# Will this change to a Trainium2 kernel pass its check?

The kernel runs 4 model parts in a row (aimv2, gmlpb, mamba370, rnnt) on the 8 cores of one Trainium2 chip. It is written with Tile and Bass and kept as a source tree under src/, which a build step joins into one file. The check builds it, runs it in the instruction-level simulator with the race detector on, and compares the outputs with a reference. The source before the change passes.

## The change

~~~diff
--- a/src/aimv2/attend.py
+++ b/src/aimv2/attend.py
@@ -54,9 +54,9 @@
             last = nc.tensor.transpose(ps[:, 128 * t:128 * t + 128], k["mixn"][:, t, :], k["ident"][:])
         self.mix_free = k.pe(last)
         k.pe.hold(nc.vector, self.mix_free)
-        for blk, lo, cols, core, cores, off, w in CLASSES:
+        for blk, lo, cols, name, core, cores, off, w in CLASSES:
             if blk == b:
-                out, cells = k["send1"][:, core:core + cores, off:off + w], ps[:, lo:lo + cols]
+                out, cells = k[name][:, core:core + cores, off:off + w], ps[:, lo:lo + cols]
                 if w == A:
                     out, cells = out.rearrange("p c (i j) -> p c i j", i=STEPS), cells.rearrange("p (i c j) -> p c i j", i=STEPS, c=CORES)
                 else:
--- a/src/aimv2/attention.py
+++ b/src/aimv2/attention.py
@@ -42,9 +42,9 @@
             feed.take(PIECES[i])
         norm.run(between)
         own = own_rows(k, k.io[XT + 4])
-        k.pool.hold(nc.sync, k.pool(nc.gpsimd.memset(k["h0"][:], 0.0)))
+        k.pool.hold(nc.gpsimd, k.pool(nc.gpsimd.memset(k["h0"][:], 0.0)))
         rows = vectors.load(k, k.io[XT + 5])
-        k.stream.issue("gu5")
+        k.stream.issue("up4")
         feed.add(project(k, 0, 2, norm, k.bank[2], scaled[0]), project(k, 1, 2, norm, k.bank[3], scaled[1]))
         feed.drain()
         k.act.hold(nc.tensor)
@@ -58,7 +58,7 @@
         k.act.hold(nc.tensor)
         k.pe.hold(nc.gpsimd)
         permute(k)
-        k.stream.issue("down01")
+        k.stream.issue("down00")
         attend.weights(0, 0)
         for b in range(3):
             for g in range(3):
@@ -67,11 +67,12 @@
                 elif b < 2:
                     attend.weights(b + 1, 0)
                 if g == 0 and b:
-                    attend.place(b - 1)
+                    placed = attend.place(b - 1)
                 attend.products(b, g, lambda r: scores.step(1 + r % 2, b + 1))
             attend.normalize(b)
         end = attend.place(2)
-        finished(k, "send1", (k.dve, end))
+        finished(k, "send1a", (k.dve, placed))
+        finished(k, "send1b", (k.dve, end))
         finished(k, list(vectors.PLAN), (k.io[XT + 5], rows))
         finished(k, ["xo_0", "xo_1", "gm_0", "gm_1"], (k.io[XT + 4], own))
 
--- a/src/aimv2/config.py
+++ b/src/aimv2/config.py
@@ -6,7 +6,8 @@
 BLOCKS = [(0, 512), (512, 512), (1024, 256)]
 VTILES = [(0, 4), (4, 4), (8, 2)]
 GROUPS = [(0, 4), (4, 4), (8, 2)]
-CLASSES = [(0, 0, 480, 0, 8, 0, A), (0, 480, 32, 0, 8, A, B), (1, 0, 256, 0, 8, AB, C), (1, 256, 256, 0, 4, ABC, D), (2, 0, 256, 4, 4, ABC, D)]
+CLASSES = [(0, 0, 480, "send1a", 0, 8, 0, A), (0, 480, 32, "send1a", 0, 8, A, B), (1, 0, 256, "send1a", 0, 8, AB, C),
+           (1, 256, 256, "send1b", 0, 4, 0, D), (2, 0, 256, "send1b", 4, 4, 0, D)]
 GROUP_TOKENS = [(0, ABC), (ABC, D)]
 HID_GROUPS = [(0, 3), (3, 3), (6, 3), (9, 3), (12, 3), (15, 3), (18, 3), (21, 1)]
 
--- a/src/aimv2/dense.py
+++ b/src/aimv2/dense.py
@@ -2,25 +2,36 @@
 from src.aimv2.gate_up import gate_up
 from src.aimv2.project import norm, project
 from src.common.dims import ACT, GELU, LN_EXP, SILU
+from src.common.feed import warm
 from src.common.section import finished, section
 from src.gmlpb import dense_in
 from src.gmlpb.loads import constants
+from src.gmlpb.position import Turn
 from src.mamba370 import weights
-ISSUE = {1: "win0", 2: "down11", 3: "wout0", 5: "wzv", 6: "mwo00", 7: "mwo01"}
+ISSUE = {1: "win2", 2: "down10", 3: "down12", 5: "wout1", 6: "wpg", 7: "mwo00"}
 def dense(k):
     nc = k.nc
     with section(k, "aimv2_dense"):
         rows = constants(k, k.io[0])
         ready = k.act(nc.scalar.activation(k["hf"][:, 1:2], k["hdt"][:, 1:2], ACT.Exp))
         added, c = project(k)
-        k.stream.issue("win1")
+        k.stream.issue("down02")
+        turn = Turn(k)
+        turn.tiles(k.bank[4:6])
         ready = norm(k, added, c)
         nc.scalar.preload_act_table_set(SILU)
+        for _ in range(2):
+            copied = turn.copy(nc.scalar, k.act)
         ready = gate_up(k, ready, lambda g: k.stream.issue(ISSUE[g]) if g in ISSUE else None)
         nc.scalar.preload_act_table_set(LN_EXP)
+        copied[0].hold(nc.tensor, copied[1])
         ready = down_first(k, 0, k.bank[4], ready)
+        turn.tiles([k.bank[5], k.bank[7]])
+        warm(k, k.bank[3], 6)
         ready = dense_in.norm_in(k, ready, [k.bank[6]])
         nc.scalar.preload_act_table_set(GELU)
+        for _ in range(2):
+            copied = turn.copy(nc.scalar, k.act)
         k.io[0].hold(nc.tensor, rows)
         k.io[0].hold(nc.vector, rows)
         done = dense_in.second_half(k, ready, k.bank[0:3])
@@ -29,11 +40,17 @@
         ready = dense_in.rstd_second(k, c)
         send = dense_in.scale_second(k, ready)
         finished(k, "gvn", (k.dve, send))
-        finished(k, ["bank0", "bank1", "bank2"], (k.act, done[2]), (k.pe, k.pe.n))
         nc.scalar.preload_act_table_set(GELU)
         banks = [k.bank[b] for b in (3, 6, 7, 5)]
+        copied[0].hold(nc.tensor, copied[1])
         counts = dense_in.first_half(k, banks)
+        k.act.hold(nc.tensor, done[2])
+        turn.tiles(k.bank[0:3] + [k.bank[4]])
         dense_in.gelu_first(k, counts, banks)
-        weights.fold(k)
-        down_first(k, 1, k.bank[4])
+        for _ in range(4):
+            turned = turn.copy(nc.vector, k.dve)
+        finished(k, "wposT", turned, (k.act, copied[1]))
+        finished(k, ["bank0", "bank1", "bank2"], turned, (k.pe, k.pe.n))
+        weights.halves(k)
+        weights.fold(k, 0)
 
--- a/src/aimv2/loads.py
+++ b/src/aimv2/loads.py
@@ -19,14 +19,14 @@
     lane.dma(k.nc.sync.dma_start(out=k["wqkv"][:, :, i, :], in_=k.ins[f"aimv2_w_{'qkv'[i]}"].rearrange("(k p) n -> p k n", p=128)))
 def own_rows(k, lane):
     nc, x, g = k.nc, k.ins["aimv2_x"], k.ins["aimv2_g_m"]
-    pid = nc.sync.partition_id()
+    pid = nc.gpsimd.partition_id()
     abc, d = k["xo_0"], k["xo_1"]
-    lane.dma(nc.sync.dma_start(out=abc[0:A, :], in_=x[0:480, :].rearrange("(i r) f -> i r f", i=10)[:, bass.ds(pid * 6, 6), :]))
+    lane.dma(nc.gpsimd.dma_start(out=abc[0:A, :], in_=x[0:480, :].rearrange("(i r) f -> i r f", i=10)[:, bass.ds(pid * 6, 6), :]))
     for out, lo, hi, n in ((abc[A:AB, :], 480, 512, B), (abc[AB:ABC, :], 512, 768, C)):
-        lane.dma(nc.sync.dma_start(out=out, in_=x[lo:hi, :][bass.ds(pid * n, n), :]))
+        lane.dma(nc.gpsimd.dma_start(out=out, in_=x[lo:hi, :][bass.ds(pid * n, n), :]))
     for n in range(2):
-        lane.dma(nc.sync.dma_start(out=d[D * n:D * n + D, :], in_=x[768:1280, 512 * n:512 * n + 512][bass.ds(pid * D, D), :]))
-        lane.dma(nc.sync.dma_start(out=k["gm_1"][D * n:D * n + D, :], in_=g[512 * n:512 * n + 512].partition_broadcast(D)))
-    lane.dma(nc.sync.dma_start(out=k["gm_0"][:], in_=g.partition_broadcast(ABC)))
+        lane.dma(nc.gpsimd.dma_start(out=d[D * n:D * n + D, :], in_=x[768:1280, 512 * n:512 * n + 512][bass.ds(pid * D, D), :]))
+        lane.dma(nc.gpsimd.dma_start(out=k["gm_1"][D * n:D * n + D, :], in_=g[512 * n:512 * n + 512].partition_broadcast(D)))
+    lane.dma(nc.gpsimd.dma_start(out=k["gm_0"][:], in_=g.partition_broadcast(ABC)))
     return lane.n
 
--- a/src/aimv2/plan.py
+++ b/src/aimv2/plan.py
@@ -1,7 +1,7 @@
 from src.aimv2.config import DIM, T
 from src.common.arena import RECV
 from src.common.arena import WORK as W
-from src.common.dims import ABC, BF16, F32, OWN
+from src.common.dims import ABC, BF16, D, F32, OWN
 XT, XN, PT = 5, 4, 8
 PLAN = {
     "hT": (W, [128, 8, T], BF16),
@@ -21,11 +21,13 @@
     "nmb0": (W + 48128, [128, 512], BF16),
     "nmb1": (W + 49152, [128, 512], BF16),
     "mixn": (W + 50176, [128, 4, 128], BF16),
-    "send1": (W + 51200, [128, 8, OWN], BF16),
+    "send1a": (W + 51200, [128, 8, ABC], BF16),
+    "send1b": (W + 52736, [128, 8, D], BF16),
     "mx": (W + 53760, [128, 10, 4], F32),
     "nm": (W + 53920, [128, 10], F32),
     "rinv": (W + 53984, [128, 12], F32),
-    "recv1": (RECV, [128, 8, OWN], BF16),
+    "recv1a": (RECV, [128, 8, ABC], BF16),
+    "recv1b": (RECV + 1536, [128, 8, D], BF16),
     "x1_0": (W, [ABC, DIM], F32),
     "x1_1": (W + 4096, [128, 512], F32),
     "h2_0": (W + 6144, [ABC, DIM], BF16),
--- a/src/aimv2/project.py
+++ b/src/aimv2/project.py
@@ -2,19 +2,19 @@
 from src.common.flips import flip, flip_out
 from src.common.norms import rstd
 def project(k):
-    nc, pe, dve, recv = k.nc, k.pe, k.dve, k["recv1"]
+    nc, pe, dve = k.nc, k.pe, k.dve
     x0, x1 = k["x1_0"], k["x1_1"]
     out = []
     for n in range(2):
         for h in range(8):
             k.stream.ready(nc.tensor, f"wo{h // 4}")
-            last = nc.tensor.matmul(k.bank[n][0:ABC, :], recv[:, h, 0:ABC], k[f"wo{h // 4}"][:, h % 4, 512 * n:512 * n + 512], start=h == 0, stop=h == 7)
+            last = nc.tensor.matmul(k.bank[n][0:ABC, :], k["recv1a"][:, h, :], k[f"wo{h // 4}"][:, h % 4, 512 * n:512 * n + 512], start=h == 0, stop=h == 7)
         pe.hold(nc.vector, pe(last))
         cols = slice(512 * n, 512 * n + 512)
         out.append(dve(nc.vector.tensor_tensor(x0[:, cols], k.bank[n][0:ABC, :], k["xo_0"][:, cols], ALU.add)))
     for h in range(8):
         for n in range(2):
-            last = nc.tensor.matmul(k.bank[2][D * n:D * n + D, :], recv[:, h, ABC:ABC + D], k[f"wo{h // 4}"][:, h % 4, 512 * n:512 * n + 512], start=h == 0, stop=h == 7)
+            last = nc.tensor.matmul(k.bank[2][D * n:D * n + D, :], k["recv1b"][:, h, :], k[f"wo{h // 4}"][:, h % 4, 512 * n:512 * n + 512], start=h == 0, stop=h == 7)
     c = pe(last)
     for j in range(2):
         k.stream.release(f"wo{j}", pe, c)
--- a/src/common/arena.py
+++ b/src/common/arena.py
@@ -7,7 +7,8 @@
 WORK = 22 * KB
 RING = 86 * KB
 SLOT = 8 * KB
-SLOTS = 15
+SLOTS = 14
+EXTRA = RING + SLOT * SLOTS
 class Arena:
     def __init__(self, nc):
         self.nc = nc
--- a/src/common/exchange.py
+++ b/src/common/exchange.py
@@ -1,6 +1,9 @@
-def send(kit, out, src, pattern, rearrange=False):
-    with kit.tc.collective(replica_groups=[list(range(8))], shared_outs=[out], sems=1) as cc:
-        how = {"rearrange": pattern} if rearrange else {"repeat": pattern}
-        inc = cc.remote_dma_broadcast_einops(out, src, remote_sem=cc.sems[0], **how)
-        cc.wait_inc(cc.sems[0], inc, acquire=[out])
+def send(k, *moves):
+    with k.tc.collective(replica_groups=[list(range(8))], shared_outs=[m[0] for m in moves], sems=len(moves)) as cc:
+        counts = []
+        for sem, (out, src, pattern) in zip(cc.sems, moves):
+            how = "rearrange" if "S" in pattern.split("->")[0] else "repeat"
+            counts.append(cc.remote_dma_broadcast_einops(out, src, remote_sem=sem, **{how: pattern}))
+        for sem, count, (out, _, _) in zip(cc.sems, counts, moves):
+            cc.wait_inc(sem, count, acquire=[out])
 
--- a/src/common/outputs.py
+++ b/src/common/outputs.py
@@ -1,13 +1,12 @@
 from src.common import exchange
-from src.common.dims import A, AB, ABC, BF16, CORES, D, STEPS, rows_a
-def gather(k, name, src, shape):
-    g = k.nc.dram_tensor(name, [CORES, *shape], BF16)
-    exchange.send(k, g[:], src, "R p f -> S R p f")
-    return g
-def store(k, out, g, width, rows):
+from src.common.dims import A, AB, ABC, BF16, CORES, D, SEQ
+def gather(k, *sources):
+    out = [k.nc.dram_tensor(name, [CORES, *t.shape], BF16) for name, t in sources]
+    exchange.send(k, *[(g[:], t, "R p f -> S R p f") for g, (_, t) in zip(out, sources)])
+    return out
+def store(k, out, g, rows):
     start = k.nc.sync.dma_start
-    for c in range(CORES):
-        start(out=rows_a(out, width)[c], in_=g[c, 0:A, :].rearrange("(i j) f -> i j f", i=STEPS))
+    start(out=out[0:480, :].rearrange("(i c j) f -> c i (j f)", c=CORES, j=SEQ), in_=g[:, 0:A, :].rearrange("c (i j) f -> c i (j f)", j=SEQ))
     if rows >= AB:
         start(out=out[480:512, :].rearrange("(c r) f -> c r f", c=8), in_=g[:, A:AB, :])
     if rows >= ABC:
--- a/src/common/vectors.py
+++ b/src/common/vectors.py
@@ -18,7 +18,7 @@
     return k["cols"][:, FIRST[name]:FIRST[name] + n]
 def load(k, lane):
     nc, ins, rows = k.nc, k.ins, k["rows"]
-    start, pid = nc.sync.dma_start, nc.sync.partition_id()
+    start, pid = nc.gpsimd.dma_start, nc.gpsimd.partition_id()
     for name, lo in FIRST.items():
         if name != "taps":
             src = ins[name].rearrange("(k p) -> k p", p=128)
--- a/src/gmlpb/dense_out.py
+++ b/src/gmlpb/dense_out.py
@@ -1,6 +1,8 @@
+from src.aimv2.down import down_rest
 from src.common.dims import ABC, ALU
 from src.common.section import finished, section
 from src.mamba370.own import norm_in
+from src.mamba370.weights import tap_diagonals
 def dense_out(k):
     nc, pe, dve = k.nc, k.pe, k.dve
     with section(k, "gmlpb_out"):
@@ -16,9 +18,10 @@
         c = pe(nc.tensor.matmul(k.bank[5][0:ABC, :], k["ones"][row, 0:ABC], k["brow"][row, 0:512], start=False, stop=True))
         for h in range(2):
             k.stream.release(f"wout{h}", pe, c)
-        k.stream.issue("rdn1")
         pe.hold(nc.vector, c)
         c = dve(nc.vector.tensor_tensor(y[:], k.bank[5][0:ABC, :], k["y0_0"][:, 0:512], ALU.add))
         finished(k, "y1", (dve, c))
         finished(k, "send4", (dve, norm_in(k, c, k.bank[6])))
+        down_rest(k, k.bank[4])
+        tap_diagonals(k)
 
--- a/src/gmlpb/plan.py
+++ b/src/gmlpb/plan.py
@@ -1,9 +1,10 @@
-from src.common.arena import RECV
+from src.common.arena import EXTRA, RECV
 from src.common.arena import WORK as W
 from src.common.dims import ABC, BF16, CORES, F32
 from src.gmlpb.config import DIM, HALF, T
+WPP = [W + 12352, W + 13888, W + 16640, W + 18176, *(EXTRA + 1536 * i for i in range(4))]
 PLAN = {
-    **{f"wpp{i}": (W + 1536 * i, [ABC, CORES, ABC], BF16) for i in range(8)},
+    **{f"wpp{i}": (WPP[i], [ABC, CORES, ABC], BF16) for i in range(8)},
     "y1": (W + 15552, [ABC, DIM], BF16),
     "wposT": (W + 20480, [ABC, CORES, T], BF16),
     "gs": (W + 41728, [ABC, HALF], BF16),
--- a/src/gmlpb/position.py
+++ b/src/gmlpb/position.py
@@ -1,5 +1,4 @@
 from src.common.dims import A, AB, ABC, BF16
-from src.common.lanes import Ring
 def permute(k):
     g = k.nc.gpsimd
     for t in range(8):
@@ -12,16 +11,21 @@
         if t % 4 == 3:
             k.stream.release(name, k.pool, c)
     return c
-def turn(k):
-    nc, ring = k.nc, Ring([k.bank[6], k.bank[7]])
-    for t in range(8):
-        bank = ring.take(nc.tensor)
-        ps = bank[:].bitcast(BF16)[0:ABC, 0:768].rearrange("p (c t) -> p c t", c=8)
-        for c in range(8):
-            last = nc.tensor.transpose(ps[:, c], k[f"wpp{t}"][:, c, :], k["ident"][0:ABC, 0:ABC])
-        count = k.pe(last)
-        engine, lane = (nc.vector, k.dve) if t % 2 else (nc.scalar, k.act)
+class Turn:
+    def __init__(self, k):
+        self.k, self.done, self.open = k, 0, []
+    def tiles(self, banks):
+        k = self.k
+        for bank in banks:
+            ps, t = bank[:].bitcast(BF16)[0:ABC, 0:768].rearrange("p (c t) -> p c t", c=8), self.done
+            for c in range(8):
+                last = k.nc.tensor.transpose(ps[:, c], k[f"wpp{t}"][:, c, :], k["ident"][0:ABC, 0:ABC])
+            self.open.append((t, ps, k.pe(last)))
+            self.done += 1
+    def copy(self, engine, lane):
+        k = self.k
+        t, ps, count = self.open.pop(0)
         k.pe.hold(engine, count)
-        copy = engine.tensor_copy if t % 2 else engine.copy
-        ring.give((lane, lane(copy(k["wposT"][:, :, ABC * t:ABC * t + ABC], ps))))
+        copy = engine.copy if engine is k.nc.scalar else engine.tensor_copy
+        return lane, lane(copy(k["wposT"][:, :, ABC * t:ABC * t + ABC], ps))
 
--- a/src/gmlpb/spatial.py
+++ b/src/gmlpb/spatial.py
@@ -1,8 +1,8 @@
-from src.aimv2.down import down_rest
+from src.aimv2.down import down_first
 from src.common.dims import ABC
 from src.common.section import finished, section
 from src.gmlpb.config import TILE
-from src.mamba370.weights import tap_diagonals
+from src.mamba370.weights import fold
 def spatial(k):
     nc, pe = k.nc, k.pe
     with section(k, "gmlpb_spatial"):
@@ -22,7 +22,7 @@
         finished(k, "send3", copied[2], copied[3])
         for b in range(4):
             finished(k, f"bank{b}", (pe, pe.n), copied[b])
-        tap_diagonals(k)
-        down_rest(k, k.bank[4])
-        k.stream.issue("rup1")
+        down_first(k, 1, k.bank[4])
+        fold(k, 1)
+        fold(k, 2)
 
--- a/src/mamba370/plan.py
+++ b/src/mamba370/plan.py
@@ -10,7 +10,7 @@
     "mjunk": (W + 17920, [AB, 512], BF16),
     "send4": (W + 18944, [128, 4, AB], BF16),
     "mstats": (W + 64896, [128, 8], F32),
-    "recv4": (RECV + 8704, [128, 4, CORES, AB], BF16),
+    "recv4": (RECV + 8704, [128, CORES, 4, AB], BF16),
     "mhT": (W + 20480, [128, 4, T], BF16),
     "pre": (W + 24576, [128, 4, 516], BF16),
     "u": (W + 28704, [128, 4, T], BF16),
--- a/src/mamba370/project.py
+++ b/src/mamba370/project.py
@@ -7,8 +7,8 @@
     ready = []
     for t, (engine, lane) in enumerate(((nc.vector, k.dve), (nc.scalar, k.act), (nc.vector, k.dve), (nc.gpsimd, k.pool))):
         copy = engine.copy if engine is nc.scalar else engine.tensor_copy
-        ready.append((lane, lane(copy(hT[:, t, 0:480].rearrange("p (i c j) -> p i c j", i=STEPS, c=CORES), recv[:, t, :, 0:A].rearrange("p c (i j) -> p i c j", i=STEPS)))))
-    ready.append((k.dve, k.dve(nc.vector.tensor_copy(hT[:, :, 480:512].rearrange("p k (c j) -> p k c j", c=CORES), recv[:, :, :, A:AB]))))
+        ready.append((lane, lane(copy(hT[:, t, 0:480].rearrange("p (i c j) -> p i c j", i=STEPS, c=CORES), recv[:, :, t, 0:A].rearrange("p c (i j) -> p i c j", i=STEPS)))))
+    ready.append((k.dve, k.dve(nc.vector.tensor_copy(hT[:, :, 480:512].rearrange("p k (c j) -> p k c j", c=CORES), recv[:, :, :, A:AB].rearrange("p c k j -> p k c j")))))
     return ready
 class Project:
     def __init__(self, k, banks, conv_banks):
--- a/src/mamba370/sequence.py
+++ b/src/mamba370/sequence.py
@@ -11,6 +11,8 @@
         for lane, c in in_order(k):
             lane.hold(nc.tensor, c)
         ran = steps(k, p, k.bank[0])
+        k.pe.hold(nc.sync)
+        k.stream.issue("rdn1")
         nc.scalar.preload_act_table_set(EXP)
         p.tile(2, nc.scalar, k.act)
         p.tile(3, nc.vector, k.dve)
--- a/src/mamba370/weights.py
+++ b/src/mamba370/weights.py
@@ -1,32 +1,24 @@
 from src.common.dims import ALU
 from src.common.vectors import column
-from src.mamba370.config import Z
-def fold(k):
-    nc, dve, wf, cols, taps = k.nc, k.dve, k["wf"], column(k, "mamba370_g_a", 8), column(k, "taps", 16)
-    k.stream.ready(nc.vector, "wzv", "wpg")
+def halves(k):
+    taps = column(k, "taps", 16)
+    k.dve(k.nc.vector.tensor_scalar(taps, taps, 0.5, None, ALU.mult))
+    k.dve(k.nc.vector.tensor_scalar(k["ghalf"][:], column(k, "mamba370_g_a", 8)[:, 4:8], 0.5, None, ALU.mult))
+def fold(k, part):
+    nc, dve, wf, cols = k.nc, k.dve, k["wf"], column(k, "mamba370_g_a", 8)
+    name, src, n = ("wpg", k["wpg"], 260) if part == 2 else ("wzv", k["wzv"][:, part], 256)
+    k.stream.ready(nc.vector, name)
+    lo, g, half = 256 * part, k["ghalf"][:] if part == 0 else cols[:, 4:8], (0.5, ALU.mult) if part == 0 else (None,)
+    for kt in range(4):
+        last = nc.vector.tensor_scalar(wf[:, kt, lo:lo + n], src[:, kt, 0:n], cols[:, kt:kt + 1], half[0], ALU.mult, *half[1:])
+    dve(last)
     dve.hold(nc.vector)
-    parts = ((0, k["wzv"][:, 0], 256), (256, k["wzv"][:, 1], 256), (512, k["wpg"], 260))
-    for lo, src, n in parts:
-        for kt in range(4):
-            if lo == Z:
-                last = nc.vector.tensor_scalar(wf[:, kt, lo:lo + n], src[:, kt, 0:n], cols[:, kt:kt + 1], 0.5, ALU.mult, ALU.mult)
-            else:
-                last = nc.vector.tensor_scalar(wf[:, kt, lo:lo + n], src[:, kt, 0:n], cols[:, kt:kt + 1], None, ALU.mult)
-    dve(last)
-    dve(nc.vector.tensor_scalar(taps, taps, 0.5, None, ALU.mult))
-    half = dve(nc.vector.tensor_scalar(k["ghalf"][:], cols[:, 4:8], 0.5, None, ALU.mult))
-    dve.hold(nc.vector, half)
-    for lo, src, n in parts:
-        g = k["ghalf"][:] if lo == Z else cols[:, 4:8]
-        for kt in range(4):
-            last = nc.vector.scalar_tensor_tensor(wf[:, kt, lo:lo + n], src[:, kt + 4, 0:n], g[:, kt:kt + 1], wf[:, kt, lo:lo + n], ALU.mult, ALU.add)
-    c = dve(last)
-    for name in ("wzv", "wpg"):
-        k.stream.release(name, dve, c)
+    for kt in range(4):
+        last = nc.vector.scalar_tensor_tensor(wf[:, kt, lo:lo + n], src[:, kt + 4, 0:n], g[:, kt:kt + 1], wf[:, kt, lo:lo + n], ALU.mult, ALU.add)
+    k.stream.release(name, dve, dve(last), last=part > 0)
 def tap_diagonals(k):
     nc = k.nc
-    k.dve.hold(nc.gpsimd)
     for j in range(16):
-        last = nc.gpsimd.tensor_scalar(k["dtap"][:, j, :], k["ident"][:], column(k, "taps", 16)[:, j:j + 1], None, ALU.mult)
-    k.pool(last)
+        last = nc.vector.tensor_scalar(k["dtap"][:, j, :], k["ident"][:], column(k, "taps", 16)[:, j:j + 1], None, ALU.mult)
+    k.dve(last)
 
--- a/src/schedule.py
+++ b/src/schedule.py
@@ -5,7 +5,6 @@
 from src.common.dims import A, AB, ABC
 from src.common.section import section
 from src.gmlpb import loads as gmlpb_loads
-from src.gmlpb import position
 from src.gmlpb.dense_out import dense_out
 from src.gmlpb.spatial import spatial
 from src.mamba370 import loads as mamba_loads
@@ -18,22 +17,25 @@
     outs = k.outs
     consts.build(k)
     attention(k)
-    exchange.send(k, k["recv1"][:], k["send1"][:], "R e S t -> S e R t", rearrange=True)
-    with section(k, "gmlpb_position"):
-        position.turn(k)
+    turn = "R e S t -> S e R t"
+    exchange.send(k, (k["recv1a"][:], k["send1a"][:], turn), (k["recv1b"][:], k["send1b"][:], turn))
+    with section(k, "vectors"):
         vectors.turn(k, k.bank[4:6])
     dense(k)
-    exchange.send(k, k["recv2"][:], k["gvn"][:].rearrange("p (s f) -> p s f", s=8), "R t S f -> S t R f", rearrange=True)
+    exchange.send(k, (k["recv2"][:], k["gvn"][:].rearrange("p (s f) -> p s f", s=8), "R t S f -> S t R f"))
     spatial(k)
-    exchange.send(k, k["recv3"][:], k["send3"][:], "R f S q t -> S f R q t", rearrange=True)
+    exchange.send(k, (k["recv3"][:], k["send3"][:], "R f S q t -> S f R q t"))
     dense_out(k)
-    exchange.send(k, k["recv4"][:], k["send4"][:], "R p q l -> S p q R l")
+    exchange.send(k, (k["recv4"][:], k["send4"][:], "R p q l -> S p R q l"))
     sequence(k)
-    exchange.send(k, k["recv5"][:], k["send5"][:], "R p S f l -> S p R f l", rearrange=True)
+    exchange.send(k, (k["recv5"][:], k["send5"][:], "R p S f l -> S p R f l"))
     last(k)
-    outputs.store(k, outs[0], outputs.gather(k, "y0_first", k["y0_0"][:], [ABC, 1024]), 1024, ABC)
-    outputs.store_last(k, outs[0], outputs.gather(k, "y0_last", k["y0_1"][:], [128, 512]))
-    outputs.store(k, outs[1], outputs.gather(k, "y1_all", k["y1"][:], [ABC, 512]), 512, ABC)
-    outputs.store(k, outs[2], outputs.gather(k, "y2_all", k["y2"][:], [AB, 1024]), 1024, AB)
-    outputs.store(k, outs[3], outputs.gather(k, "y3_all", k["y3"][:], [A, 512]), 512, A)
+    first, rest, y1 = outputs.gather(k, ("y0_first", k["y0_0"][:]), ("y0_rest", k["y0_1"][:]), ("y1_all", k["y1"][:]))
+    outputs.store(k, outs[0], first, ABC)
+    outputs.store_last(k, outs[0], rest)
+    outputs.store(k, outs[1], y1, ABC)
+    y2, = outputs.gather(k, ("y2_all", k["y2"][:]))
+    outputs.store(k, outs[2], y2, AB)
+    y3, = outputs.gather(k, ("y3_all", k["y3"][:]))
+    outputs.store(k, outs[3], y3, A)
 
~~~

## Review

The diff moves the eight wpp tiles in src/gmlpb/plan.py to W + 12352, 13888, 16640, 18176 and to EXTRA, and delays their transposes into the dense section. This look, from that hunk, asks which tiles every plan places from W, RECV or a ring base, and at which offsets and shapes, so that sharers of those bytes can be named.

~~~text
$ grep -rnE '\((W|RECV|RING|EXTRA|WORK|KEEP)[ ,+]|\(W \+|\[.*(F32|BF16)\),?$' src
src/aimv2/plan.py:7:    "hT": (W, [128, 8, T], BF16),
src/aimv2/plan.py:8:    "wqkv": (W + 20480, [128, 8, 3, 128], BF16),
src/aimv2/plan.py:9:    "qT": (W + 26624, [128, T], BF16),
src/aimv2/plan.py:10:    "kT": (W + 29184, [128, T], BF16),
src/aimv2/plan.py:11:    "v": (W + 31744, [128, 10, 132], BF16),
src/aimv2/plan.py:12:    "garows": (W + 34400, [8, 128], BF16),
src/aimv2/plan.py:13:    "ga": (W + 34400 + 256, [128, 8], F32),
src/aimv2/plan.py:14:    "stats1": (W + 34688, [128, 2, 16], F32),
src/aimv2/plan.py:15:    "junk0": (W + 34816, [128, DIM], BF16),
src/aimv2/plan.py:16:    "junk1": (W + 36864, [128, DIM], BF16),
src/aimv2/plan.py:17:    **{f"xn{i}": (W + 38912 + 2048 * i, [128, DIM], BF16) for i in range(XN)},
src/aimv2/plan.py:18:    **{f"xt{i}": (W + 47104 + 2048 * i, [128, DIM], BF16) for i in range(XT)},
src/aimv2/plan.py:19:    **{f"pT{i}": (W + 38912 + 1024 * i, [128, 512], BF16) for i in range(PT)},
src/aimv2/plan.py:20:    "diag": (W + 47104, [128, 4, 128], BF16),
src/aimv2/plan.py:21:    "nmb0": (W + 48128, [128, 512], BF16),
src/aimv2/plan.py:22:    "nmb1": (W + 49152, [128, 512], BF16),
src/aimv2/plan.py:23:    "mixn": (W + 50176, [128, 4, 128], BF16),
src/aimv2/plan.py:24:    "send1": (W + 51200, [128, 8, OWN], BF16),
src/aimv2/plan.py:25:    "mx": (W + 53760, [128, 10, 4], F32),
src/aimv2/plan.py:26:    "nm": (W + 53920, [128, 10], F32),
src/aimv2/plan.py:27:    "rinv": (W + 53984, [128, 12], F32),
src/aimv2/plan.py:28:    "recv1": (RECV, [128, 8, OWN], BF16),
src/aimv2/plan.py:29:    "x1_0": (W, [ABC, DIM], F32),
src/aimv2/plan.py:30:    "x1_1": (W + 4096, [128, 512], F32),
src/aimv2/plan.py:31:    "h2_0": (W + 6144, [ABC, DIM], BF16),
src/aimv2/plan.py:32:    "h2_1": (W + 8192, [128, 512], BF16),
src/aimv2/plan.py:33:    "h2T": (W + 9216, [128, 8, OWN], BF16),
src/aimv2/plan.py:34:    "y0_0": (W + 12352, [ABC, DIM], BF16),
src/aimv2/plan.py:35:    "y0_1": (W + 14400, [128, 512], BF16),
src/aimv2/plan.py:36:    "stats2": (W + 15424, [128, 16], F32),
src/aimv2/plan.py:37:    "hid": (W + 32768, [128, 22, OWN], BF16),
src/aimv2/plan.py:38:    "sg0": (W + 39808, [128, 3, OWN], BF16),
src/aimv2/plan.py:39:    "sg1": (W + 40768, [128, 3, OWN], BF16),
src/aimv2/plan.py:40:    "xo_0": (W + 59136, [ABC, DIM], BF16),
src/aimv2/plan.py:41:    "xo_1": (W + 61184, [128, 512], BF16),
src/aimv2/plan.py:42:    "gm_0": (W + 62208, [ABC, DIM], BF16),
src/aimv2/plan.py:43:    "gm_1": (W + 64256, [128, 512], BF16),
src/aimv2/attend.py:52:        ps = bank[:].bitcast(BF16)
src/common/outputs.py:4:    g = k.nc.dram_tensor(name, [CORES, *shape], BF16)
src/common/consts.py:4:    "ident": (CONST, [128, 128], BF16),
(122 lines in all)
~~~

The print held the aimv2 plan: y0_0 at W + 12352, y0_1 at W + 14400, send1 at W + 51200 and mx at W + 53760; 122 lines exist, so the other plans did not show. This look, from the plan files named in the diff, asks what the gmlpb plan places near wpp, y0_0, y1 and recv2.

~~~text
$ grep -rnE ': \((W|RECV|EXTRA|WPP|CONST|KEEP|RING)[^)]*\)?|WPP|import' src/gmlpb
src/gmlpb/dense_in.py:1:from src.common.dims import ABC, ACT, ALU
src/gmlpb/dense_in.py:2:from src.common.flips import flip, flip_out
src/gmlpb/dense_in.py:3:from src.common.norms import row_stats, rstd
src/gmlpb/dense_in.py:4:from src.common.vectors import column
src/gmlpb/dense_in.py:5:from src.gmlpb.config import DIM, HALF, TILE, U_GROUPS
src/gmlpb/plan.py:1:from src.common.arena import RECV
src/gmlpb/plan.py:2:from src.common.arena import WORK as W
src/gmlpb/plan.py:3:from src.common.dims import ABC, BF16, CORES, F32
src/gmlpb/plan.py:4:from src.gmlpb.config import DIM, HALF, T
src/gmlpb/plan.py:6:    **{f"wpp{i}": (W + 1536 * i, [ABC, CORES, ABC], BF16) for i in range(8)},
src/gmlpb/plan.py:7:    "y1": (W + 15552, [ABC, DIM], BF16),
src/gmlpb/plan.py:8:    "wposT": (W + 20480, [ABC, CORES, T], BF16),
src/gmlpb/plan.py:9:    "gs": (W + 41728, [ABC, HALF], BF16),
src/gmlpb/plan.py:10:    "bs": (W + 44800, [ABC, HALF], BF16),
src/gmlpb/plan.py:11:    "brow": (W + 47872, [128, HALF], BF16),
src/gmlpb/plan.py:12:    "gxn": (W + 50976, [ABC, DIM], BF16),
src/gmlpb/plan.py:13:    "ghT": (W + 52000, [128, 4, ABC], BF16),
src/gmlpb/plan.py:14:    "gstats": (W + 52768, [ABC, 32], F32),
src/gmlpb/plan.py:15:    "gv": (W + 52896, [ABC, HALF], F32),
src/gmlpb/plan.py:16:    "send3": (W + 52896, [ABC, CORES, 2, ABC], BF16),
src/gmlpb/plan.py:17:    "prod": (W + 55968, [ABC, 16, ABC], BF16),
src/gmlpb/plan.py:18:    "gvn": (W + 59040, [ABC, HALF], BF16),
src/gmlpb/plan.py:19:    "uT": (W + 62112, [ABC, 16, ABC], BF16),
src/gmlpb/plan.py:20:    "recv2": (RECV + 2560, [ABC, CORES, 192], BF16),
src/gmlpb/plan.py:21:    "recv3": (RECV + 5632, [ABC, CORES, 2, ABC], BF16),
src/gmlpb/dense_out.py:1:from src.common.dims import ABC, ALU
src/gmlpb/dense_out.py:2:from src.common.section import finished, section
src/gmlpb/dense_out.py:3:from src.mamba370.own import norm_in
src/gmlpb/loads.py:1:from src.common.dims import A, AB, ABC, CORES, rows_a
src/gmlpb/loads.py:2:from src.gmlpb.config import DIM, HALF, T
src/gmlpb/position.py:1:from src.common.dims import A, AB, ABC, BF16
src/gmlpb/position.py:2:from src.common.lanes import Ring
src/gmlpb/spatial.py:1:from src.aimv2.down import down_rest
src/gmlpb/spatial.py:2:from src.common.dims import ABC
src/gmlpb/spatial.py:3:from src.common.section import finished, section
src/gmlpb/spatial.py:4:from src.gmlpb.config import TILE
src/gmlpb/spatial.py:5:from src.mamba370.weights import tap_diagonals
~~~

The earlier print showed the aimv2 offsets but not the mamba370 plan, where the diff reshapes recv4. This look, from the hunk on src/mamba370/plan.py, asks which tiles of that plan lie in W, RECV or a ring tail that the wpp tiles at EXTRA could share.

~~~text
$ grep -rnE . src/mamba370/plan.py
1:from src.common.arena import RECV
2:from src.common.arena import WORK as W
3:from src.common.dims import AB, BF16, CORES, F32
4:from src.mamba370.config import DIM, T
5:PLAN = {
6:    "wf": (W + 6144, [128, 4, 772], BF16),
7:    "dtap": (W + 41728, [128, 16, 128], BF16),
8:    "ghalf": (W + 46336, [128, 4], F32),
9:    "hn": (W + 16896, [AB, 512], BF16),
10:    "mjunk": (W + 17920, [AB, 512], BF16),
11:    "send4": (W + 18944, [128, 4, AB], BF16),
12:    "mstats": (W + 64896, [128, 8], F32),
13:    "recv4": (RECV + 8704, [128, 4, CORES, AB], BF16),
14:    "mhT": (W + 20480, [128, 4, T], BF16),
15:    "pre": (W + 24576, [128, 4, 516], BF16),
16:    "u": (W + 28704, [128, 4, T], BF16),
17:    "zs": (W + 32800, [128, 2, T], BF16),
18:    "xb": (W + 34848, [4, T], F32),
19:    "ab": (W + 36896, [4, T], F32),
20:    "dt": (W + 38944, [4, T], F32),
21:    "run": (W + 47872, [4, T], F32),
22:    "th0": (W + 49920, [128, T], BF16),
23:    "th1": (W + 50944, [128, T], BF16),
24:    "runc": (W + 51968, [128, 4, 4], F32),
25:    "dtc": (W + 52032, [128, 4, 4], F32),
26:    "vd": (W + 52096, [128, 4, 4, 64], BF16),
27:    "gtd": (W + 54144, [128, 4, 128], BF16),
28:    "gto": (W + 55168, [128, 768], BF16),
29:    "fdd": (W + 56704, [128, 4, 128], BF16),
30:    "fdo": (W + 57728, [128, 768], BF16),
31:    "dg": (W + 59264, [128, 4, 128], F32),
32:    **{f"ltd{i}": (W + 61312 + 1024 * i, [128, 4, 128], BF16) for i in range(2)},
33:    **{f"lto{i}": (W + (63360 if i == 0 else 4096), [128, 768], BF16) for i in range(2)},
34:    "mix": (W, [128, T], F32),
35:    "send5": (W + 2048, [128, CORES, 2, AB], BF16),
36:    "recv5": (RECV + 12800, [128, CORES, 2, AB], BF16),
37:    "mg": (W + 24576, [128, 16, AB], BF16),
38:    "sq": (W + 26624, [128, 16, AB], BF16),
39:    "y2": (W + 22528, [AB, DIM], BF16),
40:}
~~~

The first print gave the aimv2 tiles and 122 lines in all. This look, from the hunk on src/common/arena.py that sets SLOTS to 14 and adds EXTRA, asks how src/common defines the arena and its slots, and where the sections, finished and the weight stream stand.

~~~text
$ grep -rnE 'SLOT|WORK|RECV|EXTRA|RING|KB|def |wpp|class ' src/common
src/common/section.py:3:def section(k, name):
src/common/section.py:18:def finished(k, names, *at):
src/common/kit.py:4:class Banks:
src/common/kit.py:5:    def __init__(self, k):
src/common/kit.py:7:    def __getitem__(self, b):
src/common/kit.py:13:class Kit:
src/common/kit.py:14:    def __init__(self, tc, ins, outs, plans):
src/common/kit.py:24:    def place(self, name, offset, shape, dtype=BF16):
src/common/kit.py:29:    def __getitem__(self, name):
src/common/outputs.py:3:def gather(k, name, src, shape):
src/common/outputs.py:7:def store(k, out, g, width, rows):
src/common/outputs.py:15:def store_last(k, out, g):
src/common/arena.py:3:KB = 1024
src/common/arena.py:4:TOTAL = 206 * KB
src/common/arena.py:6:RECV = 6 * KB
src/common/arena.py:7:WORK = 22 * KB
src/common/arena.py:8:RING = 86 * KB
src/common/arena.py:9:SLOT = 8 * KB
src/common/arena.py:10:SLOTS = 15
src/common/arena.py:11:class Arena:
src/common/arena.py:12:    def __init__(self, nc):
src/common/arena.py:17:    def place(self, name, offset, shape, dtype=BF16):
src/common/dims.py:9:def rows_a(t, width):
src/common/feed.py:1:class Feed:
src/common/feed.py:2:    def __init__(self, *pieces):
src/common/feed.py:4:    def add(self, *pieces):
src/common/feed.py:6:    def take(self, n=1):
src/common/feed.py:17:    def drain(self):
src/common/feed.py:20:def warm(k, bank, n, columns=512):
src/common/stream.py:1:from src.common.arena import RING, SLOT, SLOTS
src/common/stream.py:4:class Stream:
src/common/stream.py:5:    def __init__(self, k, loads):
src/common/stream.py:7:        self.slot = [Lane(k.tc, f"slot{s}") for s in range(SLOTS)]
src/common/stream.py:9:        self.credit, self.arrival, self.freed = [()] * SLOTS, {}, set()
src/common/stream.py:12:    def restart(self):
src/common/stream.py:13:        self.credit, self.arrival = [()] * SLOTS, {}
src/common/stream.py:14:    def issue(self, upto):
src/common/stream.py:18:            s = self.next % SLOTS
src/common/stream.py:19:            old = self.loads[self.next - SLOTS][0] if self.next >= SLOTS else None
src/common/stream.py:23:            t = k.place(name, RING + SLOT * s, shape)
(64 lines in all)
~~~

The prints gave 15 slots of 8 KB from RING and placed ghalf at W + 46336 and dtap at W + 41728, the start of gs, with bs from W + 44800. Hazards now named: stream credit with 14 slots, a release with last=, ghalf or dtap over gs and bs, wpp under y0_0. This look, from the Stream class, asks how issue, ready and release order slots.

~~~text
$ cat -n src/common/stream.py | sed -n '1,60p'
1	from src.common.arena import RING, SLOT, SLOTS
2	from src.common.lanes import Lane
3	from src.common.section import finished
4	class Stream:
5	    def __init__(self, k, loads):
6	        self.k, self.loads, self.next = k, loads, 0
7	        self.slot = [Lane(k.tc, f"slot{s}") for s in range(SLOTS)]
8	        self.place = {load[0]: i for i, load in enumerate(loads)}
9	        self.credit, self.arrival, self.freed = [()] * SLOTS, {}, set()
10	        k.lanes += self.slot
11	        k.loose |= set(self.slot)
12	    def restart(self):
13	        self.credit, self.arrival = [()] * SLOTS, {}
14	    def issue(self, upto):
15	        k = self.k
16	        while self.next <= self.place[upto]:
17	            name, shape, parts = self.loads[self.next]
18	            s = self.next % SLOTS
19	            old = self.loads[self.next - SLOTS][0] if self.next >= SLOTS else None
20	            assert old is None or old in self.freed, f"{name} would overwrite {old}, which is still in use"
21	            for lane, count in self.credit[s]:
22	                lane.hold(k.nc.sync, count)
23	            t = k.place(name, RING + SLOT * s, shape)
24	            for where, src in parts(k):
25	                self.slot[s].dma(k.nc.sync.dma_start(out=t[where], in_=src))
26	            self.arrival[name] = self.slot[s].n
27	            self.credit[s] = ()
28	            finished(k, name, (self.slot[s], self.slot[s].n))
29	            self.next += 1
30	    def ready(self, engine, *names):
31	        for name in names:
32	            if name in self.arrival:
33	                self.slot[self.place[name] % SLOTS].hold(engine, self.arrival[name])
34	    def release(self, name, lane, count, last=True):
35	        s = self.place[name] % SLOTS
36	        arrived = [(self.slot[s], self.arrival[name])] if name in self.arrival else []
37	        finished(self.k, name, *arrived, (lane, count))
38	        if last:
39	            self.credit[s] = ((lane, count),)
40	            self.freed.add(name)
~~~

The plan prints showed where wf, ghalf, gs, bs, gv and uT lie but not who reads them. This look, from the calls to norm_in, second_half, scale_second, first_half and gelu_first in the hunk on src/aimv2/dense.py, asks which engines read gs, bs and banks 0 to 2, and what done and counts hold.

~~~text
$ cat -n src/gmlpb/dense_in.py | sed -n '1,80p'
1	from src.common.dims import ABC, ACT, ALU
2	from src.common.flips import flip, flip_out
3	from src.common.norms import row_stats, rstd
4	from src.common.vectors import column
5	from src.gmlpb.config import DIM, HALF, TILE, U_GROUPS
6	def _weight(k, f, n):
7	    out = []
8	    while n:
9	        step = min(n, 1024 - f % 1024)
10	        out.append((f"win{f // 1024}", f % 1024, step))
11	        f, n = f + step, n - step
12	    return out
13	def norm_in(k, ready, banks):
14	    nc, dve, act = k.nc, k.dve, k.act
15	    x, st, xn = k["y0_0"], k["gstats"], k["gxn"]
16	    act.hold(nc.vector, row_stats(k, st, x, ABC, 1, [(dve, ready)]))
17	    c = dve(nc.vector.tensor_scalar(xn[:], x[:, 0:DIM], st[:, 0:1], st[:, 2:3], ALU.subtract, ALU.mult))
18	    dve.hold(nc.tensor, c)
19	    view, c = flip(k, banks[0], xn[:], ABC, 4)
20	    return flip_out(k, k["ghT"][:], view, c, column(k, "gmlpb_g_a0", 8))
21	def second_half(k, ready, banks):
22	    nc, pe, act = k.nc, k.pe, k.act
23	    k.dve.hold(nc.tensor, ready)
24	    done = []
25	    for j in range(3):
26	        ps = banks[j]
27	        (name, c0, n), = _weight(k, HALF + 512 * j, 512)
28	        k.stream.ready(nc.tensor, name)
29	        for kt in range(4):
30	            nc.tensor.matmul(ps[0:ABC, :], k["ghT"][:, kt, :], k[name][:, kt, c0:c0 + n], start=kt == 0, stop=False)
31	        c = pe(nc.tensor.matmul(ps[0:ABC, :], k["ones"][32:33, 0:ABC], k["brow"][32:33, 512 * j:512 * j + 512], start=False, stop=True))
32	        pe.hold(nc.scalar, c)
33	        done.append(act(nc.scalar.activation(k["gv"][:, 512 * j:512 * j + 512], ps[0:ABC, :], ACT.Gelu_apprx_tanh)))
34	    return done
35	def norm_second(k, done):
36	    nc, act, dve = k.nc, k.act, k.dve
37	    v, st = k["gv"], k["gstats"]
38	    for j in range(3):
39	        act.hold(nc.vector, done[j])
40	        dve(nc.vector.bn_stats(st[:, 8 + 6 * j:14 + 6 * j], v[:, 512 * j:512 * j + 512]))
41	    dve.hold(nc.vector)
42	    return dve(nc.vector.bn_aggr(st[:, 0:2], st[:, 8:26]))
43	def rstd_second(k, ready):
44	    st = k["gstats"]
45	    return rstd(k, st[:, 2:3], st[:, 1:2], [(k.dve, ready)])
46	def scale_second(k, ready):
47	    nc, dve = k.nc, k.dve
48	    v, vn, st = k["gv"], k["gvn"], k["gstats"]
49	    k.act.hold(nc.vector, ready)
50	    dve(nc.vector.tensor_scalar(vn[:], v[:], st[:, 0:1], st[:, 2:3], ALU.subtract, ALU.mult))
51	    dve.hold(nc.vector)
52	    dve(nc.vector.tensor_tensor(vn[:], vn[:], k["gs"][:], ALU.mult))
53	    dve.hold(nc.vector)
54	    return dve(nc.vector.tensor_tensor(vn[:], vn[:], k["bs"][:], ALU.add))
55	def first_half(k, banks):
56	    nc, pe, out = k.nc, k.pe, []
57	    for g, (u0, cnt) in enumerate(U_GROUPS):
58	        ps = banks[g]
59	        for i in range(cnt):
60	            f = TILE * (u0 + i)
61	            for name, c0, n in _weight(k, f, TILE):
62	                k.stream.ready(nc.tensor, name)
63	                lo = (1024 * int(name[3]) + c0) - f
64	                o = ps[lo:lo + n, TILE * i:TILE * i + ABC]
65	                for kt in range(4):
66	                    last = nc.tensor.matmul(o, k[name][:, kt, c0:c0 + n], k["ghT"][:, kt, :], start=kt == 0, stop=kt == 3)
67	        out.append(pe(last))
68	    for j in range(3):
69	        k.stream.release(f"win{j}", pe, pe.n)
70	    return out
71	def gelu_first(k, counts, banks):
72	    for g, (u0, cnt) in enumerate(U_GROUPS):
73	        k.pe.hold(k.nc.scalar, counts[g])
74	        for i in range(cnt):
75	            last = k.nc.scalar.activation(k["uT"][:, u0 + i, :], banks[g][0:ABC, TILE * i:TILE * i + TILE], ACT.Gelu_apprx_tanh, bias=k["ucols"][:, u0 + i:u0 + i + 1])
76	        k.act(last)
~~~

The Stream class answers: release accepts last, and issue asserts that the load SLOTS places earlier is freed, then holds sync on its credit. In dense_in.py lines 52 and 54 read gs and bs on the vector engine. This look, from the issue names in the diff, asks where every issue and release stands.

~~~text
$ grep -rnE '\.issue\(|\.release\(|restart\(|Stream\(|ISSUE|^ *\(f?"(wo|gu|up|down|win|wpos|wzv|wpg|mwo|rup|rdn|wout)|LOADS|def (weights|stream|loads)|load\("' src
src/main.py:25:    k.stream = Stream(k, schedule.LOADS)
src/aimv2/down.py:11:        k.stream.release(f"down{n}{j}", pe, c, last=last_use)
src/aimv2/down.py:24:            k.stream.release(f"down{n}{j}", pe, c)
src/aimv2/project.py:20:        k.stream.release(f"wo{j}", pe, c)
src/aimv2/dense.py:9:ISSUE = {1: "win0", 2: "down11", 3: "wout0", 5: "wzv", 6: "mwo00", 7: "mwo01"}
src/aimv2/dense.py:16:        k.stream.issue("win1")
src/aimv2/dense.py:19:        ready = gate_up(k, ready, lambda g: k.stream.issue(ISSUE[g]) if g in ISSUE else None)
src/aimv2/attention.py:47:        k.stream.issue("gu5")
src/aimv2/attention.py:61:        k.stream.issue("down01")
src/aimv2/attend.py:9:    def weights(self, b, g):
src/aimv2/gate_up.py:29:                        k.stream.release(name, pe, c)
src/schedule.py:15:LOADS = [*gmlpb_loads.POSITION, *aimv2_loads.FIRST, *aimv2_loads.DOWN[0], *gmlpb_loads.W_IN, *aimv2_loads.DOWN[1],
src/common/section.py:5:        lane.restart()
src/common/section.py:6:    k.stream.restart()
src/common/stream.py:12:    def restart(self):
src/common/lanes.py:4:    def restart(self):
src/common/lanes.py:21:    def restart(self):
src/gmlpb/dense_in.py:69:        k.stream.release(f"win{j}", pe, pe.n)
src/gmlpb/dense_out.py:18:            k.stream.release(f"wout{h}", pe, c)
src/gmlpb/dense_out.py:19:        k.stream.issue("rdn1")
src/gmlpb/position.py:13:            k.stream.release(name, k.pool, c)
src/gmlpb/spatial.py:27:        k.stream.issue("rup1")
src/mamba370/own.py:37:        k.stream.release(f"mwo{n}{h}", pe, c)
src/mamba370/weights.py:25:        k.stream.release(name, dve, c)
src/rnnt/drive.py:22:        k.stream.release(f"rin{h}", pe, c)
src/rnnt/loop.py:60:        k.stream.release(f"rback{h}", pe, pe.n)
src/rnnt/mlp.py:35:        k.stream.release(name, pe, pe.n)
src/build.py:169:    load("src.main")
~~~

The Stream class showed that release passes through finished and that restart drops credits and arrivals, without showing who orders one tile after another in the same bytes. This look, from the import in stream.py line 3, asks what section and finished do at a boundary and to which lanes they tie the end of a tile.

~~~text
$ cat -n src/common/section.py | sed -n '1,40p'
1	from contextlib import contextmanager
2	@contextmanager
3	def section(k, name):
4	    for lane in k.lanes:
5	        lane.restart()
6	    k.stream.restart()
7	    k.used, k.early, done = {}, {}, {}
8	    with k.tc.tile_critical(name=name, done=done):
9	        yield
10	        ends = [(lane, lane.n) for lane in k.lanes if lane.n and lane not in k.loose]
11	        for tensor_name, tensor in k.used.items():
12	            for lane, count in k.early.get(tensor_name, ends):
13	                done.setdefault((lane.sem, count), []).append(tensor[:])
14	        for lane in k.lanes:
15	            if lane.n:
16	                done.setdefault((lane.sem, lane.n), [])
17	    k.used = None
18	def finished(k, names, *at):
19	    for n in [names] if isinstance(names, str) else names:
20	        k.early[n] = at
~~~

section.py answers: at a section's end a tile is tied to the counts given to finished, otherwise to the last counts of all lanes that are not loose; lines inside one section carry only their own holds. ghalf at W + 46336 overlaps bs, W + 44800 to 47872, on the ABC partitions of bs, and both are used in aimv2_dense. This look, from that overlap, asks what the documentation says of two accesses by one engine.

~~~text
$ grep -rnE 'same engine|same-engine|[Ww]rite[- ]after[- ][Rr]ead|WAR|in program order|pipelin|race detector|in order on|overlap.*engine' docs
(library or docs, not printed)
~~~

The grep showed docs/trainium-docs/engines/02-vector-engine.md lines 313 to 354 on drain, same-engine order and what the race detector reports. In the diff, halves writes ghalf with no dve.hold, while the replaced fold held the vector engine first; scale_second line 54 read bs there. This look asks whether a vector write after an earlier vector read needs a wait.

~~~text
$ cat -n docs/trainium-docs/engines/02-vector-engine.md | sed -n '311,358p'
(library or docs, not printed)
~~~

The write of ghalf over bs, a write after a read on one engine, is likely closed by vector order. Still open are slot reuse and banks 4 to 7. From the LOADS name in src/schedule.py line 15, this look asks which loads stand between wpg and rdn1, and how many.

~~~text
$ grep -rnE '_loads\.[A-Z]|\(f"(mwo|r[a-z]+|wo|gu|up|gate|down|win|wout|wpos)[a-z]*\{|\("(wzv|wpg|wpos|r[a-z]+[0-9]*|mwo[0-9]*)", \[|^[A-Z_]+ = .*\["?|^SEQ|HID_GROUPS =' src
src/aimv2/down.py:11:        k.stream.release(f"down{n}{j}", pe, c, last=last_use)
src/aimv2/down.py:24:            k.stream.release(f"down{n}{j}", pe, c)
src/aimv2/config.py:5:CHUNKS = [(0, 512, 3), (512, 512, 7), (1024, 256, 9)]
src/aimv2/config.py:6:BLOCKS = [(0, 512), (512, 512), (1024, 256)]
src/aimv2/config.py:7:VTILES = [(0, 4), (4, 4), (8, 2)]
src/aimv2/config.py:8:GROUPS = [(0, 4), (4, 4), (8, 2)]
src/aimv2/config.py:9:CLASSES = [(0, 0, 480, 0, 8, 0, A), (0, 480, 32, 0, 8, A, B), (1, 0, 256, 0, 8, AB, C), (1, 256, 256, 0, 4, ABC, D), (2, 0, 256, 4, 4, ABC, D)]
src/aimv2/config.py:10:GROUP_TOKENS = [(0, ABC), (ABC, D)]
src/aimv2/config.py:11:HID_GROUPS = [(0, 3), (3, 3), (6, 3), (9, 3), (12, 3), (15, 3), (18, 3), (21, 1)]
src/aimv2/project.py:20:        k.stream.release(f"wo{j}", pe, c)
src/aimv2/loads.py:11:FIRST = [(f"wo{j}", [128, 4, 1024], _cols("aimv2_w_o", 0, 1024, 512 * j, 512 * j + 512)) for j in range(2)]
src/aimv2/loads.py:15:DOWN = [[(f"down{n}{j}", [128, 8, 512], _down(n, j, cnt)) for j, cnt in enumerate((8, 8, 6))] for n in range(2)]
src/schedule.py:15:LOADS = [*gmlpb_loads.POSITION, *aimv2_loads.FIRST, *aimv2_loads.DOWN[0], *gmlpb_loads.W_IN, *aimv2_loads.DOWN[1],
src/schedule.py:16:         *gmlpb_loads.W_OUT, *mamba_loads.W_IN, *mamba_loads.W_OUT[0], *rnnt_loads.GATES, *mamba_loads.W_OUT[1], *rnnt_loads.DENSE]
src/gmlpb/config.py:2:U_GROUPS = [(0, 5), (5, 5), (10, 5), (15, 1)]
src/gmlpb/dense_in.py:10:        out.append((f"win{f // 1024}", f % 1024, step))
src/gmlpb/dense_in.py:69:        k.stream.release(f"win{j}", pe, pe.n)
src/gmlpb/dense_out.py:18:            k.stream.release(f"wout{h}", pe, c)
src/gmlpb/loads.py:17:POSITION = [(f"wp{h}", [ABC, 4, T], _w_pos(h)) for h in range(2)]
src/gmlpb/loads.py:18:W_IN = [(f"win{j}", [128, 4, 1024], _w_in(j)) for j in (1, 2, 0)]
src/gmlpb/loads.py:19:W_OUT = [(f"wout{h}", [ABC, 8, DIM], _w_out(h)) for h in range(2)]
src/mamba370/config.py:3:BEHIND = [(0, 384), (384, 256), (640, 128)]
src/mamba370/own.py:37:        k.stream.release(f"mwo{n}{h}", pe, c)
src/mamba370/loads.py:12:W_IN = [("wzv", [128, 2, 8, 256], _zv), ("wpg", [128, 8, 260], _pg)]
src/mamba370/loads.py:13:W_OUT = [[(f"mwo{n}{h}", [128, 8, 512], _out(n, h)) for h in range(2)] for n in range(2)]
src/rnnt/drive.py:22:        k.stream.release(f"rin{h}", pe, c)
src/rnnt/loop.py:60:        k.stream.release(f"rback{h}", pe, pe.n)
src/rnnt/loads.py:13:GATES = [(f"rin{h}", [128, 2, 3, 512], _gates("rnnt_w_in", h, [(0, 0, 3)])) for h in range(2)]
src/rnnt/loads.py:14:GATES += [(f"rback{h}", [128, 2, 3, 512], _gates("rnnt_w_back", h, [(0, 2, 1), (1, 0, 2)])) for h in range(2)]
src/rnnt/loads.py:15:DENSE = [("rwo", [128, 4, 512], _plain("rnnt_w_o", 0, 512, 0, 512))]
src/rnnt/loads.py:16:DENSE += [(f"rup{h}", [128, 4, 1024], _plain("rnnt_w_mup", 1024 * h, 1024, 0, 512)) for h in range(2)]
src/rnnt/loads.py:17:DENSE += [(f"rdn{h}", [128, 8, 512], _plain("rnnt_w_mdown", 0, 512, 1024 * h, 1024 * h + 1024)) for h in range(2)]
~~~

The earlier prints left open whether banks 4, 5 and 7 carry other work while Turn in the dense hunk holds them, and whether y0_0 is written over wpp0 and wpp1 only after a PE wait. This look, from turn.tiles(k.bank[4:6]) in the diff, asks which lines of src/aimv2 take a bank from 4 on and write y0_0.

~~~text
$ grep -rnE 'k\.bank\[[^0-3]|Ring\(|k\.bank\[[0-9]:|io\[|pe\.hold\(nc\.vector|y0_[01]|flip\(|def (place|norm|down|gate|project)|return' src/aimv2
src/aimv2/down.py:2:def down_first(k, n, bank, ready=None, last_use=False):
src/aimv2/down.py:12:    pe.hold(nc.vector, c)
src/aimv2/down.py:14:    return dve(nc.vector.tensor_tensor(k["y0_0"][:, cols], bank[0:ABC, :], k["x1_0"][:, cols], ALU.add))
src/aimv2/down.py:15:def down_rest(k, bank):
src/aimv2/down.py:25:    pe.hold(nc.vector, c)
src/aimv2/down.py:26:    return dve(nc.vector.tensor_tensor(k["y0_1"][:], bank[:], k["x1_1"][:], ALU.add))
src/aimv2/norm.py:17:        self.ready[i] = self.k.io[i % XT].n
src/aimv2/norm.py:22:            k.io[i % XT].hold(nc.vector, self.ready[i])
src/aimv2/norm.py:27:            k.io[i % XT].hold(nc.scalar, self.ready[i])
src/aimv2/norm.py:39:        k.io[i % XT].hold(nc.vector, self.ready[i])
src/aimv2/norm.py:41:            k.pe.hold(nc.vector, self.turned[i - XN])
src/aimv2/norm.py:46:        self.view, self.turned[i] = flip(k, self.banks[i % 2], k[f"xn{i % XN}"], 128, 8)
src/aimv2/project.py:4:def project(k):
src/aimv2/project.py:11:            last = nc.tensor.matmul(k.bank[n][0:ABC, :], recv[:, h, 0:ABC], k[f"wo{h // 4}"][:, h % 4, 512 * n:512 * n + 512], start=h == 0, stop=h == 7)
src/aimv2/project.py:12:        pe.hold(nc.vector, pe(last))
src/aimv2/project.py:14:        out.append(dve(nc.vector.tensor_tensor(x0[:, cols], k.bank[n][0:ABC, :], k["xo_0"][:, cols], ALU.add)))
src/aimv2/project.py:21:    return out, c
src/aimv2/project.py:22:def norm(k, added, c):
src/aimv2/project.py:32:    pe.hold(nc.vector, c)
src/aimv2/project.py:45:        view, c = flip(k, k.bank[6 + n], h0[:, 512 * n:512 * n + 512], ABC, 4)
src/aimv2/project.py:50:    view, c = flip(k, k.bank[0], h1[:], 128, 4)
src/aimv2/project.py:51:    pe.hold(nc.vector, c)
src/aimv2/project.py:54:    return dve(last)
src/aimv2/plan.py:34:    "y0_0": (W + 12352, [ABC, DIM], BF16),
src/aimv2/plan.py:35:    "y0_1": (W + 14400, [128, 512], BF16),
src/aimv2/dense.py:13:        rows = constants(k, k.io[0])
src/aimv2/dense.py:21:        ready = down_first(k, 0, k.bank[4], ready)
src/aimv2/dense.py:22:        ready = dense_in.norm_in(k, ready, [k.bank[6]])
src/aimv2/dense.py:24:        k.io[0].hold(nc.tensor, rows)
src/aimv2/dense.py:25:        k.io[0].hold(nc.vector, rows)
src/aimv2/dense.py:26:        done = dense_in.second_half(k, ready, k.bank[0:3])
src/aimv2/dense.py:34:        banks = [k.bank[b] for b in (3, 6, 7, 5)]
src/aimv2/dense.py:38:        down_first(k, 1, k.bank[4])
src/aimv2/attention.py:16:        norm = Norm(k, k.bank[0:2])
src/aimv2/attention.py:19:        ga, w = k.io[XT], k.io[XT + 1:]
src/aimv2/attention.py:27:        warm(k, k.bank[7], 12)
src/aimv2/attention.py:39:                feed.add(values(k, 0, norm, k.bank[4], scaled[2]))
src/aimv2/attention.py:44:        own = own_rows(k, k.io[XT + 4])
src/aimv2/attention.py:46:        rows = vectors.load(k, k.io[XT + 5])
src/aimv2/attention.py:52:        scores = Scores(k, k.bank[0:2])
(69 lines in all)
~~~

The load list closes slot reuse: rdn1 stands 14 places after wzv, which fold(1) frees. The bank lines did not show the banks of gate_up; they put norm on 6, 7 and 0. Left to weigh is the vector order of scale_second before halves: does the changed kernel pass with the write of ghalf over bs not preceded by dve.hold?

## Verdict

1. Bytes: mamba370/plan.py line 8 puts ghalf at W + 46336, which overlaps bs on its ABC partitions (gmlpb/plan.py line 10, W + 44800, 1536 BF16 values, so to W + 47872). dense_in.py line 54 reads bs on the vector engine in scale_second.
2. Before: fold held the vector engine on its own lane after stream.ready, so the read of bs had finished before ghalf was written.
3. Now: halves writes taps and ghalf with no dve.hold. Between stand four Turn copies with PE holds; the PE waits added before them are on done[2] and copied[1], both earlier ACT work, not on the count of line 54. The hold in fold comes after the write. Only vector program order remains, so a report by the race detector is likely, not certain.
4. wpp0 and wpp1 lie under y0_0 and y0_1 (W + 12352, W + 14400); down.py lines 12 to 14 and 25 to 26 hold on a PE count after those transposes, which closes it.
5. Slots: schedule.py lines 15 and 16 place rdn1 14 loads after wzv; fold(1) frees wzv, dense_out the down tiles before sequence. stream.py line 34 has last. Closed.
6. dtap over gs and bs is written in a later section; section.py lines 10 to 13 order it. Closed.
7. Open: banks of gate_up, lines of attend.place, gpsimd DMA order. These weigh less than step 3.

Forecast: data race.

## The check

~~~text
tile_stack_aimv2_gmlpb_mamba370_rnnt.py: 50 modules, 1703 lines
E   concourse.bass_interp.WorkerRaceCondition: Worker process crashed during simulation: 1 (exit code 1), 2 (exit code 1), 3 (exit code 1), 4 (exit code 1), 5 (exit code 1), 6 (exit code 1), 7 (exit code 1), 8 (exit code 1)
E   Worker 1 raised bass_rust.RaceCondition: Single-core race (core 0)
E   WRITE(timed_kernel/ghalf_2014) without proper synchronization with prior op READ(timed_kernel/bs_1174) which is DVE instruction #141, but this WRITE is only synchronized with DVE instructions through #140.
E   Prior Instruction I-1879 : DVE TensorTensor wait:S[dve]>=106 out=[dt.bfloat16@timed_kernel/gvn_1873_set:[[1536, 96], [1, 1536]]] in=[dt.bfloat16@timed_kernel/gvn_1873_set:[[1536, 96], [1, 1536]], dt.bfloat16@timed_kernel/bs_1174_set:[[1536, 96], [1, 1536]]] op=AluOpType.add  update:S[dve]++1 layer=timed_kernel
E   Current Instruction I-2015 : DVE TensorScalarPtr out=[dt.float32@timed_kernel/ghalf_2014_set:[[4, 128], [1, 4]]] in=[dt.float32@timed_kernel/cols_1158_set+12:[[72, 128], [1, 4]], 0.5] op0=AluOpType.mult reverse0=False op1=AluOpType.bypass reverse1=False apply_transpose=False is_tensor_scalar_addr=False is_scalar_tensor_tensor=False is_tensor_tensor_scan=False negate_second_output=False  update:S[dve]++1 layer=timed_kernel
E   Prior READ AP: PhysicalAccessPattern(ap=[[1536, 96], [1, 1536]], offset=0, dtype=dt.bfloat16, dynamic_ap_info=None, memref='timed_kernel/bs_1174', memsetref='timed_kernel/bs_1174_set', shape_register=None, bass_ap=None)
E   Current WRITE AP: PhysicalAccessPattern(ap=[[4, 128], [1, 4]], offset=0, dtype=dt.float32, dynamic_ap_info=None, memref='timed_kernel/ghalf_2014', memsetref='timed_kernel/ghalf_2014_set', shape_register=None, bass_ap=None)
E   Shadow view of prior READ:576
E   Shadow view of current WRITE:1393
E   Prior Instruction Traceback:
E     File "test_sim_stack_aimv2_gmlpb_mamba370_rnnt.py", line 1161, in test_tile_stack_aimv2_gmlpb_mamba370_rnnt
E       _rtest()
E     File "test_sim_stack_aimv2_gmlpb_mamba370_rnnt.py", line 867, in test_tile_stack_aimv2_gmlpb_mamba370_rnnt
E       _ret = tile_stack_aimv2_gmlpb_mamba370_rnnt_kernel(tc, ins, outs)
E     File "src/main.py:26, in tile_stack_aimv2_gmlpb_mamba370_rnnt_kernel
E       schedule__run(k)
E     File "src/schedule.py:24, in schedule__run
E       aimv2_dense__dense(k)
E     File "src/aimv2/dense.py:41, in aimv2_dense__dense
E       send = gmlpb_dense_in__scale_second(k, ready)
E     File "src/gmlpb/dense_in.py:54, in gmlpb_dense_in__scale_second
E       return dve(nc.vector.tensor_tensor(vn[:], vn[:], k["bs"][:], common_dims__ALU.add))
E   Current Instruction Traceback:
E     File "test_sim_stack_aimv2_gmlpb_mamba370_rnnt.py", line 1161, in test_tile_stack_aimv2_gmlpb_mamba370_rnnt
E       _rtest()
E     File "test_sim_stack_aimv2_gmlpb_mamba370_rnnt.py", line 867, in test_tile_stack_aimv2_gmlpb_mamba370_rnnt
E       _ret = tile_stack_aimv2_gmlpb_mamba370_rnnt_kernel(tc, ins, outs)
E     File "src/main.py:26, in tile_stack_aimv2_gmlpb_mamba370_rnnt_kernel
E       schedule__run(k)
E     File "src/schedule.py:24, in schedule__run
E       aimv2_dense__dense(k)
E     File "src/aimv2/dense.py:54, in aimv2_dense__dense
E       mamba370_weights__halves(k)
E     File "src/mamba370/weights.py:6, in mamba370_weights__halves
E       k.dve(k.nc.vector.tensor_scalar(k["ghalf"][:], common_vectors__column(k, "mamba370_g_a", 8)[:, 4:8], 0.5, None, common_dims__ALU.mult))
E   caused by RuntimeError: in instruction I-2015: OpDebugInfo(OpDebugInfoData { op_name: None, tensorizer_id: None, filename: Some("tile_stack_aimv2_gmlpb_mamba370_rnnt.py"), lineno: Some(1047), bass_funcname: Some("mamba370_weights__halves"), kernel_name: Some("test_tile_stack_aimv2_gmlpb_mamba370_rnnt:timed_kernel"), 
E   (The other workers' errors are in this exception's `raised`, and on stderr.)
1 failed
~~~

## Finding the cause

The check answers the open question: the write of ghalf at weights.py line 6 races with the read of bs at dense_in.py line 54, synchronized only through vector instruction 140 while that read is 141. This look, from the traceback, asks for the exact lines of halves and fold in the changed src/mamba370/weights.py, and where the first hold of the vector lane stands.

~~~text
$ cat -n src/mamba370/weights.py | sed -n '1,26p'
1	from src.common.dims import ALU
2	from src.common.vectors import column
3	def halves(k):
4	    taps = column(k, "taps", 16)
5	    k.dve(k.nc.vector.tensor_scalar(taps, taps, 0.5, None, ALU.mult))
6	    k.dve(k.nc.vector.tensor_scalar(k["ghalf"][:], column(k, "mamba370_g_a", 8)[:, 4:8], 0.5, None, ALU.mult))
7	def fold(k, part):
8	    nc, dve, wf, cols = k.nc, k.dve, k["wf"], column(k, "mamba370_g_a", 8)
9	    name, src, n = ("wpg", k["wpg"], 260) if part == 2 else ("wzv", k["wzv"][:, part], 256)
10	    k.stream.ready(nc.vector, name)
11	    lo, g, half = 256 * part, k["ghalf"][:] if part == 0 else cols[:, 4:8], (0.5, ALU.mult) if part == 0 else (None,)
12	    for kt in range(4):
13	        last = nc.vector.tensor_scalar(wf[:, kt, lo:lo + n], src[:, kt, 0:n], cols[:, kt:kt + 1], half[0], ALU.mult, *half[1:])
14	    dve(last)
15	    dve.hold(nc.vector)
16	    for kt in range(4):
17	        last = nc.vector.scalar_tensor_tensor(wf[:, kt, lo:lo + n], src[:, kt + 4, 0:n], g[:, kt:kt + 1], wf[:, kt, lo:lo + n], ALU.mult, ALU.add)
18	    k.stream.release(name, dve, dve(last), last=part > 0)
19	def tap_diagonals(k):
20	    nc = k.nc
21	    for j in range(16):
22	        last = nc.vector.tensor_scalar(k["dtap"][:, j, :], k["ident"][:], column(k, "taps", 16)[:, j:j + 1], None, ALU.mult)
23	    k.dve(last)
~~~

The message names a missing wait on the vector lane. This look, from the Lane class that stream.py line 2 imports, asks what hold waits for when it gets no count, and whether it can leave the wait out as already met.

~~~text
$ cat -n src/common/lanes.py | sed -n '1,40p'
1	class Lane:
2	    def __init__(self, tc, name):
3	        self.sem, self.n, self.seen = tc.alloc_semaphore(name), 0, {}
4	    def restart(self):
5	        self.n, self.seen = 0, {}
6	    def __call__(self, inst, by=1):
7	        inst.then_inc(self.sem, by)
8	        self.n += by
9	        return self.n
10	    def dma(self, inst):
11	        return self(inst, 16)
12	    def hold(self, engine, count=None):
13	        count = self.n if count is None else count
14	        if count > self.seen.get(engine.engine, 0):
15	            engine.wait_ge(self.sem, count)
16	            self.seen[engine.engine] = count
17	class Ring:
18	    def __init__(self, items):
19	        self.items, self.turn = list(items), -1
20	        self.credit = [None] * len(self.items)
21	    def restart(self):
22	        self.credit = [None] * len(self.items)
23	    def take(self, *engines):
24	        self.turn += 1
25	        credit = self.credit[self.turn % len(self.items)]
26	        for lane, count in credit or ():
27	            for engine in engines:
28	                lane.hold(engine, count)
29	        return self.items[self.turn % len(self.items)]
30	    def give(self, *credit, back=0):
31	        self.credit[(self.turn - back) % len(self.items)] = credit
~~~

lanes.py answers that hold without a count waits for the lane's present n and is left out where that count is no higher than the one recorded as seen for the engine, 0 at first. weights.py answers that its hold at line 15 stands after the write of ghalf at line 6. The question put to the run: does a hold at the start of halves end the race on ghalf, and does the check then pass?

The message names the write of ghalf (src/mamba370/weights.py line 6) against the read of bs (src/gmlpb/dense_in.py line 54), both on DVE: the read is instruction 141 and the write is synchronized only through 140. ghalf lies at W + 46336, inside bs, which runs from W + 44800 to W + 47872, and both are used in the section aimv2_dense. The old fold held the vector engine on its own lane before it wrote anything, so the read had finished. The change split fold into halves and fold and kept a hold only after the first pass over wf, at line 15, which comes after the write of ghalf. The waits of the four vector copies of Turn do not cover the count returned by scale_second, and program order on DVE did not satisfy the race detector for this pair.

~~~diff
--- a/src/mamba370/weights.py
+++ b/src/mamba370/weights.py
@@ -2,6 +2,7 @@
 from src.common.vectors import column
 def halves(k):
     taps = column(k, "taps", 16)
+    k.dve.hold(k.nc.vector)
     k.dve(k.nc.vector.tensor_scalar(taps, taps, 0.5, None, ALU.mult))
     k.dve(k.nc.vector.tensor_scalar(k["ghalf"][:], column(k, "mamba370_g_a", 8)[:, 4:8], 0.5, None, ALU.mult))
 def fold(k, part):
~~~

The hold makes DVE wait for its whole count, which includes the read of bs at dense_in.py line 54, before it writes taps and ghalf, so this race should end. The counts are those of earlier DVE instructions. The kernel likely passes; the banks of gate_up and the gpsimd loads stay unread.

~~~text
tile_stack_aimv2_gmlpb_mamba370_rnnt.py: 50 modules, 1704 lines
Relative error of output 0 in the simulator: 3.386e-03
Relative error of output 1 in the simulator: 5.303e-03
Relative error of output 2 in the simulator: 7.127e-03
Relative error of output 3 in the simulator: 8.398e-03
1 passed
~~~

## Why

In the section aimv2_dense, src/gmlpb/dense_in.py line 54 reads bs on DVE, and src/mamba370/weights.py later writes ghalf on DVE. ghalf lies at W + 46336, inside the range of bs, W + 44800 to W + 47872. The old fold held the vector engine on k.dve before that write; the change moved the write into halves, which had no such hold. The check raised RaceCondition: the read is DVE instruction 141, and the write was synchronized only through 140. With `k.dve.hold(k.nc.vector)` in halves before both of its writes, as the one edit, the check passed.

To carry away: in these runs, the DVE write of ghalf over bs held where the vector engine waited on k.dve between the read of bs and that write, and raced where no such hold stood there.

Read before the verdict: src/common/stream.py:1-60, src/gmlpb/dense_in.py:1-80, src/common/section.py:1-40, docs/trainium-docs/engines/02-vector-engine.md:311-358.
